# Will this change to a Trainium2 kernel pass its check?

The kernel runs 3 model parts in a row (bertb, ebf, cerebras) on the 8 cores of one Trainium2 chip. It is written with Tile and Bass and kept as a source tree under src/, which a build step joins into one file. The check builds it, runs it in the instruction-level simulator with the race detector on, and compares the outputs with a reference. The source before the change passes.

## The change

~~~diff
--- a/src/common/features.py
+++ b/src/common/features.py
@@ -10,7 +10,7 @@
         done = {(self.filled, tiles): reads, (self.emptied, tiles): [*reads, *(b[:] for b in self.banks)]}
         for end, tile in writes.items():
             done.setdefault((self.emptied, end), []).append(tile)
-        with self.ctx.tc.tile_critical(name="features", sync_engine=nc.scalar.engine, done=done):
+        with self.ctx.tc.tile_critical(name="features", sync_engine=nc.tensor.engine, done=done):
             section = SimpleNamespace(ins=self.ctx.tc.active_crit_inst)
             for m in range(tiles):
                 if m >= ring:
--- a/src/ebf/plan.py
+++ b/src/ebf/plan.py
@@ -32,9 +32,9 @@
         Buf("e.hq", (KT, 8 * Q), "e.x", "e.qkv"),
         Buf("e.hg", (KT, WIN), "e.x", "e.in"),
         *(Buf(f"e.both{half}", (m, WIN), "e.in", "e.conv") for half in range(2)),
-        Buf("e.kT", (2, T), "e.qkv", "e.att"),
-        Buf("e.qT", (HEADS, 8 * Q), "e.qkv", "e.att"),
-        Buf("e.v", (T // 128, HEADS, 128), "e.qkv", "e.att"),
+        Buf("e.kT", (2, T), "e.in", "e.att"),
+        Buf("e.qT", (HEADS, 8 * Q), "e.in", "e.att"),
+        Buf("e.v", (T // 128, HEADS, 128), "e.in", "e.att"),
         *(Buf(f"e.p{i}", (T,), "e.att", "e.att", parts=TILE) for i in range(4)),
         *(Buf(f"e.pT{i}", (T // 128, 8 * Q), "e.att", "e.att") for i in range(2)),
         Buf("e.peak", (4,), "e.att", "e.att", F32),
--- a/src/schedule.py
+++ b/src/schedule.py
@@ -52,8 +52,9 @@
     b_proj.run(ctx, "A")
     b_ffn.down(ctx, "B")
     stage(ctx)
+    b_ffn.up(ctx, "A")
     e_norm.gather(ctx, ctx.mem["b.yB"])
-    b_ffn.up(ctx, "A")
+    stage(ctx)
     b_ffn.down(ctx, "A")
     stage(ctx)
 def ebf(ctx):
@@ -66,6 +67,7 @@
     e_norm.all_tokens(ctx)
     e_local.expand(ctx, 1)
     e_local.center(ctx)
+    stage(ctx)
     last = e_local.expand(ctx, 0)
     norms.tables(ctx, last)
     normed = e_local.normalize(ctx)
~~~

## Review

The change touches the sync engine of a critical section, three buffer lifetimes and the stage order. What do the lines of src/common/features.py around the section do with semaphores and engines?

~~~text
$ cat -n src/common/features.py | sed -n '1,80p'
1	from types import SimpleNamespace
2	from src.common.matmul import accumulate
3	from src.common.types import P
4	class Features:
5	    def __init__(self, ctx, name, tiles, width, banks):
6	        self.ctx, self.tiles, self.banks = ctx, tiles, [ctx.mem.bank(b, (P, width)) for b in banks]
7	        self.filled, self.emptied = (ctx.tc.alloc_semaphore(f"{name}_{s}") for s in ("filled", "emptied"))
8	    def run(self, terms, act, reads, writes):
9	        nc, tiles, ring = self.ctx.nc, self.tiles, len(self.banks)
10	        done = {(self.filled, tiles): reads, (self.emptied, tiles): [*reads, *(b[:] for b in self.banks)]}
11	        for end, tile in writes.items():
12	            done.setdefault((self.emptied, end), []).append(tile)
13	        with self.ctx.tc.tile_critical(name="features", sync_engine=nc.scalar.engine, done=done):
14	            section = SimpleNamespace(ins=self.ctx.tc.active_crit_inst)
15	            for m in range(tiles):
16	                if m >= ring:
17	                    nc.tensor.wait_ge(self.emptied, m - ring + 1)
18	                accumulate(nc, self.banks[m % ring][:], terms(m)).then_inc(self.filled, 1)
19	            for m in range(tiles):
20	                nc.scalar.wait_ge(self.filled, m + 1)
21	                act(m, self.banks[m % ring][:]).then_inc(self.emptied, 1)
22	        return section
~~~

The section has tensor waiting on emptied and scalar waiting on filled, with both counts in the done map and a sync engine named at line 13. What does src/schedule.py order before and after the moved lines?

~~~text
$ cat -n src/schedule.py | sed -n '1,80p'
1	from contextlib import ExitStack
2	from src.bertb import attention as b_att, ffn as b_ffn, loads as b_loads, output as b_out, plan as b_plan, proj as b_proj, qkv as b_qkv
3	from src.cerebras import attention as c_att, ffn as c_ffn, loads as c_loads, norm as c_norm, pick as c_pick, plan as c_plan, proj as c_proj, qkv as c_qkv
4	from src.common import consts, norms
5	from src.common.arena import Arena
6	from src.common.context import Ctx
7	from src.common.order import stage
8	from src.common.stream import Stream
9	from src.ebf import attention as e_att, consts as e_consts, ffn as e_ffn, loads as e_loads, local as e_local, merge as e_merge, norm as e_norm, plan as e_plan, qkv as e_qkv
10	STAGES = (*b_plan.STAGES, *e_plan.STAGES, *c_plan.STAGES)
11	def buffers():
12	    return [*consts.buffers(STAGES[0], STAGES[-1]), *b_plan.buffers(), *e_plan.buffers(), *c_plan.buffers()]
13	def run(tc, ins, outs):
14	    with ExitStack() as stack:
15	        mem = Arena(tc, stack, buffers(), STAGES)
16	        ctx = Ctx(tc, {k: v[:] for k, v in ins.items()}, [o[:] for o in outs], mem, tc.nc.partition_id())
17	        ctx.stream = Stream(ctx)
18	        ctx.consts = consts.Consts(ctx)
19	        bert(ctx)
20	        ebf(ctx)
21	        cerebras(ctx)
22	def bert(ctx):
23	    b_loads.first(ctx)
24	    b_qkv.prepare(ctx)
25	    b_loads.second(ctx)
26	    e_loads.vectors(ctx)
27	    c_loads.vectors(ctx)
28	    ctx.share["b.cols"].convert(ctx, "act")
29	    norms.tables(ctx)
30	    b_loads.third(ctx)
31	    e_loads.w_in(ctx, 1)
32	    b_qkv.run(ctx)
33	    stage(ctx)
34	    b_att.run(ctx)
35	    stage(ctx)
36	    for part in "BA":
37	        b_proj.send(ctx, part)
38	    stage(ctx)
39	    for name in ("e.cols", "t.cols", "c.cols"):
40	        ctx.share[name].convert(ctx)
41	    e_consts.early(ctx)
42	    e_consts.edges_of_gathered(ctx)
43	    stage(ctx)
44	    landed = b_proj.arrived(ctx, "A")
45	    e_loads.w_in(ctx, 0, landed)
46	    e_loads.projections(ctx, landed)
47	    e_loads.output(ctx, landed)
48	    b_proj.run(ctx, "B")
49	    stage(ctx)
50	    b_ffn.up(ctx, "B")
51	    stage(ctx)
52	    b_proj.run(ctx, "A")
53	    b_ffn.down(ctx, "B")
54	    stage(ctx)
55	    e_norm.gather(ctx, ctx.mem["b.yB"])
56	    b_ffn.up(ctx, "A")
57	    b_ffn.down(ctx, "A")
58	    stage(ctx)
59	def ebf(ctx):
60	    e_norm.own_window(ctx)
61	    landed = e_norm.edges(ctx)
62	    e_qkv.prepare(ctx)
63	    e_loads.bias(ctx, landed)
64	    e_loads.merge(ctx, landed)
65	    e_loads.ffn(ctx, landed)
66	    e_norm.all_tokens(ctx)
67	    e_local.expand(ctx, 1)
68	    e_local.center(ctx)
69	    last = e_local.expand(ctx, 0)
70	    norms.tables(ctx, last)
71	    normed = e_local.normalize(ctx)
72	    e_qkv.run(ctx)
73	    stage(ctx)
74	    e_consts.local_diagonals(ctx, normed)
75	    e_att.run(ctx)
76	    stage(ctx)
77	    e_att.send(ctx)
78	    e_consts.merge_diagonals(ctx)
79	    e_local.convolve(ctx)
80	    e_local.project(ctx)
~~~

In ebf, expand, center, expand, tables and normalize stand before e_qkv.run with no stage between; the new stage falls after center. Which buffers of src/ebf/plan.py are declared, with which first and last stage names?

~~~text
$ cat -n src/ebf/plan.py | sed -n '1,80p'
1	from src.common.arena import Buf
2	from src.common.types import F32
3	from src.ebf.config import D, GATE, HEADS, KT, MERGE_TAPS, MUP, OWN, PAIR, Q, T, TAPS, TILE, TILES, WIN
4	STAGES = ("e.x", "e.in", "e.qkv", "e.att", "e.conv", "e.mix", "e.merge", "e.up", "e.down")
5	def buffers():
6	    m = GATE // 128
7	    out = [
8	        Buf("e.raw", (112,), "b.in", "b.mix"),
9	        Buf("e.cols", (112,), "b.in", "e.down", F32),
10	        Buf("t.raw", (120,), "b.in", "b.mix"),
11	        Buf("t.cols", (120,), "b.in", "e.conv", F32),
12	        Buf("e.diag", (TAPS * m, 128), "e.att", "e.conv"),
13	        Buf("e.diag3", (MERGE_TAPS * m, 128), "e.conv", "e.merge"),
14	        Buf("e.flip", (TILE,), "b.in", "e.att"),
15	        Buf("e.mask", (WIN + 8 * OWN,), "b.in", "e.merge"),
16	        Buf("e.bias", (HEADS, TILES, T), "e.x", "e.att", parts=TILE),
17	        *(Buf(f"e.w{n}", (KT, HEADS * 64), "b.mix", "e.att") for n in "qkv"),
18	        Buf("e.rows", (2, D), "b.in", "e.down", parts=1),
19	        Buf("e.bv", (HEADS * 64,), "b.in", "e.att"),
20	        Buf("e.win1", (KT, GATE), "b.qkv", "e.in"),
21	        Buf("e.win0", (KT, GATE), "b.mix", "e.in"),
22	        Buf("e.wo", (8, D), "e.x", "e.mix"),
23	        Buf("e.wout", (m, D), "b.mix", "e.conv"),
24	        Buf("e.wmerge", (m, D), "e.x", "e.merge"),
25	        Buf("e.wmup", (KT, MUP), "e.x", "e.up"),
26	        Buf("e.wmdown", (MUP // 128, D), "e.x", "e.down"),
27	        Buf("e.xn", (D,), "b.down", "e.x", parts=OWN),
28	        Buf("e.xnT", (KT, OWN), "b.down", "e.in"),
29	        Buf("e.xh", (10, KT, OWN), "b.mix", "e.in"),
30	        Buf("e.edge", (KT, 8), "e.x", "e.x"),
31	        Buf("e.ha", (KT, T), "e.x", "e.att"),
32	        Buf("e.hq", (KT, 8 * Q), "e.x", "e.qkv"),
33	        Buf("e.hg", (KT, WIN), "e.x", "e.in"),
34	        *(Buf(f"e.both{half}", (m, WIN), "e.in", "e.conv") for half in range(2)),
35	        Buf("e.kT", (2, T), "e.qkv", "e.att"),
36	        Buf("e.qT", (HEADS, 8 * Q), "e.qkv", "e.att"),
37	        Buf("e.v", (T // 128, HEADS, 128), "e.qkv", "e.att"),
38	        *(Buf(f"e.p{i}", (T,), "e.att", "e.att", parts=TILE) for i in range(4)),
39	        *(Buf(f"e.pT{i}", (T // 128, 8 * Q), "e.att", "e.att") for i in range(2)),
40	        Buf("e.peak", (4,), "e.att", "e.att", F32),
41	        *(Buf(f"e.{n}", (8 * Q,), "e.att", "e.att", F32, parts=64) for n in ("log", "inv")),
42	        Buf("e.mix", (8, 2, Q), "e.att", "e.merge"),
43	        Buf("e.got", (8, 2, Q), "e.att", "e.mix"),
44	        Buf("e.cen", (m, WIN), "e.in", "e.conv"),
45	        Buf("e.sq", (m, WIN), "e.in", "e.qkv"),
46	        Buf("e.rstd", (WIN,), "e.qkv", "e.qkv"),
47	        Buf("e.var", (WIN,), "e.qkv", "e.qkv", F32),
48	        Buf("e.z", (m, PAIR), "e.conv", "e.conv"),
49	        Buf("e.pair", (2 * KT, PAIR), "e.conv", "e.merge"),
50	        Buf("e.sum", (2 * KT, OWN), "e.merge", "e.merge"),
51	        Buf("e.hid", (MUP // 128, OWN), "e.up", "e.down"),
52	        Buf("e.hT", (KT, OWN), "e.merge", "e.up"),
53	        Buf("e.h", (D,), "e.merge", "e.up", parts=OWN),
54	        Buf("e.r", (D,), "e.merge", "e.down", F32, parts=OWN),
55	        Buf("e.t", (D,), "e.merge", "e.merge", F32, parts=OWN),
56	        Buf("e.y", (2, D), "e.down", "c.up", parts=OWN),
57	        Buf("e.small", (16,), "b.down", "e.down", F32, parts=OWN),
58	    ]
59	    return out + [Buf(f"e.{n}", (D,), "e.x", "e.merge", parts=OWN) for n in ("gm", "bm")]
~~~

The plan gives first and last stage names for each Buf. How does src/common/arena.py turn these names into addresses and pools, and what guards a reuse of bytes?

~~~text
$ cat -n src/common/arena.py | sed -n '1,80p'
1	from dataclasses import dataclass
2	from random import Random
3	from src.common.types import BF16, F32, P, size_of
4	SBUF_BYTES = 212_800
5	BANK_BYTES = 2048
6	TRIES = 400
7	BANKS = 8
8	@dataclass(frozen=True)
9	class Buf:
10	    name: str
11	    free: tuple
12	    first: str
13	    last: str
14	    dtype: object = BF16
15	    parts: int = P
16	    @property
17	    def nbytes(self):
18	        n = size_of(self.dtype)
19	        for f in self.free:
20	            n *= f
21	        return -(-n // 32) * 32
22	def assign(bufs, stages):
23	    at = {s: i for i, s in enumerate(stages)}
24	    spans = {b.name: (at[b.first], at[b.last]) for b in bufs}
25	    assert len(spans) == len(bufs) and all(a <= b for a, b in spans.values())
26	    order, dice, worst = sorted(bufs, key=lambda b: (-b.nbytes, b.name)), Random(1), None
27	    for _ in range(TRIES):
28	        offsets, worst = _place(order, spans)
29	        if worst is None:
30	            return offsets
31	        order.remove(worst)
32	        order.insert(dice.randrange(max(1, len(order) // 2)), worst)
33	    raise AssertionError(f"arena: {worst.name} ({worst.nbytes} B) does not fit in {worst.first}..{worst.last}")
34	def _place(order, spans):
35	    placed, offsets = [], {}
36	    for b in order:
37	        first, last = spans[b.name]
38	        spot = 0
39	        for low, high, a, z in sorted(placed):
40	            if a <= last and first <= z:
41	                if spot + b.nbytes <= low:
42	                    break
43	                spot = max(spot, high)
44	        if spot + b.nbytes > SBUF_BYTES:
45	            return None, b
46	        placed.append((spot, spot + b.nbytes, first, last))
47	        offsets[b.name] = spot
48	    return offsets, None
49	class Arena:
50	    def __init__(self, tc, stack, bufs, stages):
51	        self.offsets = assign(bufs, stages)
52	        self.bufs = {b.name: b for b in bufs}
53	        self.sbuf = stack.enter_context(tc.sbuf_pool(name="arena", bufs=1))
54	        self.psum = stack.enter_context(tc.psum_pool(name="banks", bufs=1))
55	        self.tiles, self.count = {}, 0
56	    def __getitem__(self, name):
57	        if name not in self.tiles:
58	            b = self.bufs[name]
59	            self.tiles[name] = self.sbuf.tile([b.parts, *b.free], b.dtype, name=name.replace(".", "_"), offset=self.offsets[name])
60	        return self.tiles[name]
61	    def fresh(self, name):
62	        self.tiles.pop(name, None)
63	        return self[name]
64	    def bank(self, first, shape, dtype=F32):
65	        self.count += 1
66	        return self.psum.tile(list(shape), dtype, name=f"bank{first}_{self.count}", offset=first * BANK_BYTES)
67	class Ring:
68	    def __init__(self, arena, slots):
69	        self.arena, self.slots, self.turn = arena, list(slots), 0
70	    def next(self, *shape, dtype=F32):
71	        slot = self.slots[self.turn % len(self.slots)]
72	        self.turn += 1
73	        return self.arena.fresh(slot) if isinstance(slot, str) else self.arena.bank(slot, shape, dtype)
~~~

The features section names sync_engine at line 13 of src/common/features.py. Which lines of docs describe tile_critical, sync_engine, the done map and explicit offsets?

~~~text
$ grep -rnE 'tile_critical|sync_engine|no_sync_barrier|offset=|done=|critical section' docs
(library or docs, not printed)
~~~

The new stage falls after center. What do expand, center and normalize of src/ebf/local.py read and write, and in what program order?

~~~text
$ cat -n src/ebf/local.py | sed -n '1,80p'
1	import concourse.bass as bass
2	from src.common import evac
3	from src.common.arena import Ring
4	from src.common.features import Features
5	from src.common.matmul import accumulate
6	from src.common.types import AF, ALU, P
7	from src.common.views import broadcast, tile_of
8	from src.ebf.config import D, GATE, HALO, KT, OWN, PAIR, TAPS, WIN
9	M = GATE // P
10	def expand(ctx, half):
11	    nc, mem, cols = ctx.nc, ctx.mem, ctx.share["e.cols"]
12	    w, x, out, key = mem[f"e.win{half}"], mem["e.hg"], mem[f"e.both{half}"], "b_in_value" if half else "b_in"
13	    terms = lambda m: [(tile_of(w[:, k, :], m, M), x[:, k, :]) for k in range(KT)]
14	    act = lambda m, ps: nc.scalar.activation(out[:, m, :], ps, AF.Gelu_apprx_tanh, bias=cols.col(key, m), scale=1.0)
15	    return Features(ctx, f"e_in{half}", M, WIN, (4, 5, 6)).run(terms, act, [w[:], x[:], cols.cols[:]], {M: out[:]})
16	def center(ctx):
17	    nc, mem = ctx.nc, ctx.mem
18	    val, cen, sq = mem["e.both1"], mem["e.cen"], mem["e.sq"]
19	    ps = mem.bank(7, (P, WIN))
20	    accumulate(nc, ps[:], ((ctx.consts.ones[:], val[:, m, :]) for m in range(M)))
21	    nc.vector.scalar_tensor_tensor(out=cen[:], in0=broadcast(ps[:], 1, M), scalar=-1.0 / GATE, in1=val[:], op0=ALU.mult, op1=ALU.add)
22	    nc.vector.tensor_tensor(out=sq[:], in0=cen[:], in1=cen[:], op=ALU.mult)
23	def normalize(ctx):
24	    nc, mem, cols = ctx.nc, ctx.mem, ctx.share["e.cols"]
25	    cen, sq, rstd, var = mem["e.cen"], mem["e.sq"], mem["e.rstd"], mem["e.var"]
26	    ps = mem.bank(7, (P, WIN))
27	    accumulate(nc, ps[:], ((ctx.consts.ones[:], sq[:, m, :]) for m in range(M)))
28	    nc.scalar.activation(var[:], ps[:], AF.Ln, bias=ctx.consts.eps[:], scale=1.0 / GATE)
29	    nc.scalar.activation(rstd[:], var[:], AF.Exp, scale=-0.5)
30	    nc.vector.tensor_tensor(out=cen[:], in0=cen[:], in1=broadcast(rstd[:], 1, M), op=ALU.mult)
31	    for m in range(M):
32	        nc.vector.tensor_scalar(out=cen[:, m, :], in0=cen[:, m, :], scalar1=cols.col("g_s", m), scalar2=cols.col("b_s", m), op0=ALU.mult, op1=ALU.add)
33	    edges(ctx, cen, 0, HALO)
34	    return edges(ctx, cen, WIN - HALO, HALO)
35	def edges(ctx, t, start, n, at=None):
36	    mask = ctx.mem["e.mask"][:, bass.ds(ctx.pid * OWN + (start if at is None else at), n)]
37	    part = t[:, :, start : start + n]
38	    return ctx.nc.vector.tensor_tensor(out=part, in0=part, in1=broadcast(mask, 1, part.shape[1]), op=ALU.mult)
39	def convolve(ctx):
40	    nc, mem = ctx.nc, ctx.mem
41	    ring, z, diag = Ring(mem, (6, 7)), mem["e.z"], mem["e.diag"]
42	    for m0 in range(0, M, 4):
43	        ps = ring.next(P, 4, PAIR)
44	        for i in range(4):
45	            accumulate(nc, ps[:, i, :], ((diag[:, j * M + m0 + i, :], mem["e.cen"][:, m0 + i, j : j + PAIR]) for j in range(TAPS)))
46	        gate = mem["e.both0"][:, m0 : m0 + 4, HALO - 1 : HALO - 1 + PAIR]
47	        nc.vector.tensor_tensor(out=z[:, m0 : m0 + 4, :], in0=ps[:], in1=gate, op=ALU.mult)
48	def project(ctx):
49	    nc, mem, cols = ctx.nc, ctx.mem, ctx.share["e.cols"]
50	    ring = Ring(mem, (6, 7))
51	    for m in range(D // P):
52	        ps = ring.next(P, PAIR)
53	        accumulate(nc, ps[:], ((tile_of(mem["e.wout"][:, k, :], m, KT), mem["e.z"][:, k, :]) for k in range(M)))
54	        evac.add_bias(nc, ("act", "dve")[m % 2], mem["e.pair"][:, KT + m, :], ps[:], cols.col("b_out", m))
~~~

e.kT, e.qT and e.v now claim an arena address from stage e.in on. Which code in src/ebf/qkv.py first opens and writes them, and with which banks and engines?

~~~text
$ cat -n src/ebf/qkv.py | sed -n '1,80p'
1	from src.common import evac
2	from src.common.arena import Ring
3	from src.common.attention import Values
4	from src.common.matmul import accumulate, chunks
5	from src.common.types import P
6	from src.common.views import broadcast
7	from src.ebf.config import HEADS, KT, Q, T
8	def prepare(ctx):
9	    ctx.nc.gpsimd.memset(ctx.mem["e.qT"][:], 0.0)
10	    ctx.nc.gpsimd.memset(ctx.mem["e.kT"][64:, 1, :], 0.0)
11	    ctx.nc.gpsimd.memset(ctx.mem["e.v"][:, :, :, 64:], 1.0)
12	def run(ctx):
13	    nc, mem, cols = ctx.nc, ctx.mem, ctx.share["e.cols"]
14	    acc = Ring(mem, (0, 1, 2, 3))
15	    for name, src, pieces in (("q", mem["e.hq"], ((0, 8 * Q),)), ("k", mem["e.ha"], chunks(T, 384))):
16	        w = mem[f"e.w{name}"]
17	        for start, n in pieces:
18	            for slot, parts in ((0, P), (1, 64)):
19	                ps = acc.next(P, 400)
20	                accumulate(nc, ps[:parts, :n], ((w[:, k, slot * P : slot * P + parts], src[:, k, start : start + n]) for k in range(KT)))
21	                if name == "k":
22	                    evac.add_bias(nc, "act", mem["e.kT"][:parts, slot, start : start + n], ps[:parts, :n], cols.col(f"k{slot}", 0, parts))
23	                    continue
24	                for base in range(0, parts, 64):
25	                    out = mem["e.qT"][base : base + 64, 2 * slot + base // 64, :]
26	                    evac.add_bias(nc, "dve", out, ps[base : base + 64, :n], cols.col(f"q{slot}", 0, 64, base), 0.125)
27	def values(ctx):
28	    mem = ctx.mem
29	    tile = lambda t: [(mem["e.ha"][:, k, t * P : (t + 1) * P], mem["e.wv"][:, k, :]) for k in range(KT)]
30	    v, bias = mem["e.v"], mem["e.bv"][:].rearrange("p (h e) -> p h e", e=64)
31	    pairs = range(0, T // P, 2)
32	    out = [v[:, t : t + 2, :, :64] for t in pairs]
33	    return Values([[tile(t), tile(t + 1)] for t in pairs], out, broadcast(bias, 1, 2), [mem["e.ha"][:], mem["e.wv"][:], mem["e.bv"][:]])
~~~

The docs search pointed to lines 118 to 179 of programming-models/02-tile.md for sections with done. What do those lines say sync_engine does, at entry and at exit, when done is given?

~~~text
$ cat -n docs/trainium-docs/programming-models/02-tile.md | sed -n '117,182p'
(library or docs, not printed)
~~~

e_qkv.prepare memsets e.qT and parts of e.kT and e.v before the first expand is traced. The arena packs by stage names and the three buffers now start at e.in. Which other buffers does src/bertb/plan.py place, and until which stage, so that sizes and overlaps can be worked out?

~~~text
$ cat -n src/bertb/plan.py | sed -n '1,70p'
1	from src.bertb.config import A, A_TOKENS, B, B_TOKENS, D, FF, GROUP, HEADS, KT, T
2	from src.common.arena import Buf
3	from src.common.types import F32
4	STAGES = ("b.in", "b.qkv", "b.att", "b.mix", "b.up", "b.down")
5	def buffers():
6	    out = [
7	        *(Buf(f"b.x{part}{half}", (m // 2, D), "b.in", "b.qkv") for half in range(2) for part, m in GROUP.items()),
8	        Buf("b.xT", (KT, T), "b.in", "b.att"),
9	        *(Buf(f"b.w{n}", (KT, HEADS * 64), "b.in", "b.att") for n in "qkv"),
10	        Buf("b.bv", (HEADS * 64,), "b.in", "b.att"),
11	        Buf("b.raw", (32,), "b.in", "b.qkv"),
12	        Buf("b.cols", (32,), "b.in", "b.down", F32),
13	        Buf("b.rows", (2, D), "b.in", "b.down", parts=1),
14	        Buf("b.kT", (HEADS, T), "b.qkv", "b.att"),
15	        Buf("b.qT", (HEADS, T // 2), "b.qkv", "b.att"),
16	        Buf("b.v", (T // 128, HEADS, 128), "b.qkv", "b.att"),
17	        *(Buf(f"b.pT{i}", (T // 128, 384), "b.att", "b.att") for i in range(2)),
18	        Buf("b.part", (2, 3, 3), "b.att", "b.att", F32),
19	        Buf("b.top", (2, 3), "b.att", "b.att"),
20	        *(Buf(f"b.{n}", (384,), "b.att", "b.att", F32, parts=64) for n in ("log", "inv")),
21	        Buf("b.wo", (8, D), "b.in", "b.up"),
22	        Buf("b.mark", (1,), "b.mix", "b.mix"),
23	        Buf("b.wup", (KT, FF), "b.in", "b.down"),
24	        Buf("b.wdown", (FF // 128, D), "b.in", "b.down"),
25	        *(Buf(f"b.{n}", (D,), "b.in", "b.up", parts=B) for n in ("ga", "ba")),
26	        *(Buf(f"b.{n}", (D,), "b.in", "b.down", parts=B) for n in ("gm", "bm")),
27	    ]
28	    for part, tokens, own in (("A", A_TOKENS, A), ("B", B_TOKENS, B)):
29	        late = "b.down" if part == "A" else "b.up"
30	        out += [
31	            Buf(f"b.mix{part}", (8, 2, own // 2), "b.att", "b.up"),
32	            Buf(f"b.got{part}", (2, 8, own // 2), "b.att", "b.up"),
33	            Buf(f"b.own{part}", (D,), "b.in", "b.up", parts=own),
34	            Buf(f"b.r{part}", (D,), "b.mix", late, F32, parts=own),
35	            Buf(f"b.h{part}", (D,), "b.mix", "b.up", parts=own),
36	            Buf(f"b.x1T{part}", (KT, own), "b.mix", late),
37	            *(Buf(f"b.hid{part}{i}", (FF // 256, own), late, late) for i in range(2)),
38	            Buf(f"b.y{part}", (D,), late, "c.x", parts=own),
39	            Buf(f"b.small{part}", (16,), "b.mix", late, F32, parts=own),
40	        ]
41	    return out
~~~

Widened lifetimes need the sizes of every buffer. Which values do the config files of src give for T, KT, Q, WIN, GATE, HEADS and the others?

~~~text
$ grep -rnE '^[A-Z_, ]+ = ' src
src/ebf/config.py:1:T, D, FF, GATE, MUP = 768, 768, 3072, 1536, 1536
src/ebf/config.py:2:HEADS, HD = 3, 64
src/ebf/config.py:3:KT = D // 128
src/ebf/config.py:4:OWN = 96
src/ebf/config.py:5:GROUP = 6
src/ebf/config.py:6:HALO = 4
src/ebf/config.py:7:WIN = OWN + 2 * HALO
src/ebf/config.py:8:PAIR = OWN + 2
src/ebf/config.py:9:Q = 49
src/ebf/config.py:10:TILE = 2 * Q
src/ebf/config.py:11:TILES = 4
src/ebf/config.py:12:XH = 828
src/ebf/config.py:13:TAPS, MERGE_TAPS = 7, 3
src/ebf/config.py:14:SHARD = ("core_a", "core_b")
src/ebf/merge.py:9:M = GATE // P
src/ebf/plan.py:4:STAGES = ("e.x", "e.in", "e.qkv", "e.att", "e.conv", "e.mix", "e.merge", "e.up", "e.down")
src/ebf/ffn.py:7:M = MUP // P
src/ebf/loads.py:6:PADDED = 1540
src/ebf/local.py:9:M = GATE // P
src/schedule.py:10:STAGES = (*b_plan.STAGES, *e_plan.STAGES, *c_plan.STAGES)
src/common/arena.py:4:SBUF_BYTES = 212_800
src/common/arena.py:5:BANK_BYTES = 2048
src/common/arena.py:6:TRIES = 400
src/common/arena.py:7:BANKS = 8
src/common/stream.py:2:RING = 12
src/common/evac.py:2:ADD = ALU.add
src/common/attention.py:5:ENGINES = ("dve", "act")
src/common/types.py:4:ALU = mybir.AluOpType
src/common/types.py:5:AF = mybir.ActivationFunctionType
src/common/types.py:6:AX = mybir.AxisListType
src/common/types.py:7:P = 128
src/common/types.py:8:CORES = 8
src/common/types.py:9:ALL_CORES = [list(range(CORES))]
src/common/types.py:10:EPS = 1e-05
src/common/attention_twice.py:21:    RING = 3
src/common/attention_twice.py:22:    LEAD = 2
src/common/attention_twice.py:23:    SLOTS = ((3, 4), (5, 6))
src/common/norms.py:3:CHUNK = 384
src/cerebras/config.py:1:T, D, FF, HALF = 256, 1536, 6144, 768
src/cerebras/config.py:2:HD = 128
(71 lines in all)
~~~

The arena keeps buffers of the third network too. Which Buf lines does src/cerebras/plan.py hold, and from which stage do they start?

~~~text
$ grep -rnE 'Buf\(' src/cerebras/plan.py
7:        *(Buf(f"c.w{n}", (KT, 256), "e.conv", "c.qkv") for n in "qkv"),
8:        Buf("c.wup", (KT, HM * 128), "e.conv", "c.up"),
9:        Buf("c.wo", (KT, COLS), "e.mix", "c.proj"),
10:        Buf("c.wdown", (HM, D), "e.mix", "c.down"),
11:        Buf("c.raw", (64,), "b.in", "b.mix"),
12:        Buf("c.cols", (64,), "b.in", "c.up", F32),
13:        Buf("c.bv", (256,), "e.mix", "c.qkv"),
14:        Buf("c.rows", (2, COLS), "b.in", "c.out", parts=1),
15:        Buf("c.mask", (384,), "e.mix", "c.att"),
16:        Buf("c.xn", (768,), "e.down", "c.x", parts=OWN),
17:        Buf("c.xnT", (KH, OWN), "e.down", "c.qkv"),
18:        Buf("c.xh", (8, KH, OWN), "e.conv", "c.x"),
19:        Buf("c.hT", (KT, SLOTS * OWN), "c.x", "c.qkv"),
20:        Buf("c.kT", (2, T), "c.qkv", "c.att"),
21:        Buf("c.qT", (2, T), "c.qkv", "c.att"),
22:        Buf("c.v", (TILES, 2, 128), "c.qkv", "c.att"),
23:        *(Buf(f"c.p{i}", (T,), "c.att", "c.att") for i in range(3)),
24:        *(Buf(f"c.pT{i}", (TILES, 128), "c.att", "c.att") for i in range(3)),
25:        *(Buf(f"c.peak{i}", (3,), "c.att", "c.att", F32) for i in range(3)),
26:        Buf("c.mix", (3, 128), "c.att", "c.norm"),
27:        Buf("c.got", (8, 3, 128), "c.x", "c.proj"),
28:        Buf("c.x3", (8, COLS), "e.conv", "c.proj", parts=OWN),
29:        Buf("c.pick", (2 * 128 + OWN,), "e.merge", "c.proj", parts=OWN),
30:        Buf("c.res", (TILES, COLS), "c.proj", "c.out", F32),
31:        Buf("c.pack", (TILES, PACK), "c.proj", "c.up", F32),
32:        Buf("c.all", (8, TILES, PACK), "c.x", "c.norm", F32),
33:        Buf("c.small", (TILES, 2), "c.norm", "c.norm", F32),
34:        Buf("c.x2", (TILES, D), "c.norm", "c.norm"),
35:        Buf("c.h2T", (KT, T), "c.norm", "c.up"),
36:        Buf("c.hid", (HM, T), "c.up", "c.down"),
37:        Buf("c.part", (TILES, D), "c.down", "c.out"),
38:        *(Buf(f"c.sums{t}", (8, COLS), "c.x", "c.out") for t in range(TILES)),
39:        *(Buf(f"c.y{t}", (COLS,), "c.out", "c.out") for t in range(TILES)),
40:        *(Buf(f"c.ys{t}", (D,), "c.x", "c.out") for t in range(TILES)),
~~~

Which buffers does src/common/consts.py declare over all stages, adding to the load in each stage?

~~~text
$ cat -n src/common/consts.py | sed -n '1,60p'
1	from src.common.arena import Buf
2	from src.common.types import ALU, EPS, F32, P
3	def buffers(first, last):
4	    return [Buf("k.ident", (P,), first, last), Buf("k.ones", (P,), first, last),
5	            Buf("k.power", (1,), first, last, F32), Buf("k.eps", (1,), first, last, F32), Buf("k.zeros", (4,), first, last)]
6	class Consts:
7	    def __init__(self, ctx):
8	        nc, mem = ctx.nc, ctx.mem
9	        self.ident, self.ones = mem["k.ident"], mem["k.ones"]
10	        nc.gpsimd.memset(self.ident[:], 0.0)
11	        nc.gpsimd.affine_select(out=self.ident[:], in_=self.ident[:], compare_op=ALU.not_equal, fill=1.0, base=0, pattern=[[-1, P]], channel_multiplier=1)
12	        nc.vector.memset(self.ones[:], 1.0)
13	        self.eps, self.zeros, self.power = mem["k.eps"], mem["k.zeros"], mem["k.power"]
14	        nc.vector.memset(self.power[:], -0.5)
15	        nc.vector.memset(self.eps[:], EPS)
16	        nc.vector.memset(self.zeros[:], 0.0)
~~~

The cycle hazard is weighed as closed, while the arena search at e.in stays open. Does the check accept the changed kernel?

## Verdict

1. The change alters the sync engine of the Features section, moves b_ffn.up A ahead of the gather, adds two stages, and starts e.kT, e.qT and e.v at e.in.
2. Engine: features.py lines 10 to 21 give done for reads, banks and writes, and PE is in the body. The semaphores and the waits in the body are unchanged.
3. Cycle: e_qkv.prepare writes e.qT, e.kT and e.v before the new stage, while expand 0 reads e.win0 and e.hg after it. With first stage e.qkv they could share bytes and form a cycle; with e.in the arena keeps them apart. The buffers e.cen, e.sq and e.both1 start at e.in as well.
4. Memory is the heaviest risk. The three add 3072 + 2368 + 4608 = 10048 bytes at e.in. By the plan sizes the stage then holds about 210304 of 212800 bytes.
5. The sum fits, but whether the 400 tries find a packing was not worked out and stays open. It likely packs, since a buffer that fails is put back at a random place in the first half of the order.
6. Likely outcome: the kernel passes.

Forecast: passes.

## The check

~~~text
tile_stack_bertb_ebf_cerebras.py: 46 modules, 1746 lines
Relative error of output 0 in the simulator: 2.595e-03
Relative error of output 1 in the simulator: 4.678e-03
Relative error of output 2 in the simulator: 5.329e-03
1 passed
~~~

## What the pass rests on

The check passed, so the arena found a packing with the three buffers live from e.in. The lines did not show which bytes they would share otherwise. Does the kernel still build when their first stage goes back to e.qkv while the new stage stays?

The first stage e.in of e.kT, e.qT and e.v keeps their bytes apart from e.win0 and e.hg. e_qkv.prepare writes the three with memsets traced before the new stage, and expand 0 reads e.win0 and e.hg after it. With first stage e.qkv the arena may lay them on those bytes. The memset must then wait for a read that the barrier places later, while the barrier stands behind the memset. Tile's scheduler should likely report a deadlock at the build.

~~~diff
--- a/src/ebf/plan.py
+++ b/src/ebf/plan.py
@@ -32,9 +32,9 @@
         Buf("e.hq", (KT, 8 * Q), "e.x", "e.qkv"),
         Buf("e.hg", (KT, WIN), "e.x", "e.in"),
         *(Buf(f"e.both{half}", (m, WIN), "e.in", "e.conv") for half in range(2)),
-        Buf("e.kT", (2, T), "e.in", "e.att"),
-        Buf("e.qT", (HEADS, 8 * Q), "e.in", "e.att"),
-        Buf("e.v", (T // 128, HEADS, 128), "e.in", "e.att"),
+        Buf("e.kT", (2, T), "e.qkv", "e.att"),
+        Buf("e.qT", (HEADS, 8 * Q), "e.qkv", "e.att"),
+        Buf("e.v", (T // 128, HEADS, 128), "e.qkv", "e.att"),
         *(Buf(f"e.p{i}", (T,), "e.att", "e.att", parts=TILE) for i in range(4)),
         *(Buf(f"e.pT{i}", (T // 128, 8 * Q), "e.att", "e.att") for i in range(2)),
         Buf("e.peak", (4,), "e.att", "e.att", F32),
~~~

Deadlock at the build: Tile's scheduler likely finds a memset of e.kT, e.qT or e.v waiting for a tile slot of e.win0 or e.hg across the new stage.

~~~text
tile_stack_bertb_ebf_cerebras.py: 46 modules, 1746 lines
E   concourse.bass_interp.DeadlockException: Deadlock detected!
E   Tile e_qT_1822 (needed by I-1823, InstMemset from src/ebf/qkv.py:9) is waiting for a slot of tag 'offset=152416 bytes=2368 bufs=1 align_bytes=32' of pool 'arena' (bufs=1); live tiles on the bytes of that tag's free slots: e_win0_1112.
E   Tile e_v_1826 (needed by I-1827, InstMemset from src/ebf/qkv.py:11) is waiting for a slot of tag 'offset=147808 bytes=4608 bufs=1 align_bytes=32' of pool 'arena' (bufs=1); live tiles on the bytes of that tag's free slots: e_hg_1809, e_win0_1112.
E   If tiles on the same bytes must be live at the same time, give one of them other bytes, for example with offset= or a larger ring window.
Core 0 deadlocked waiting for tile slot e_qT_1822 (space=SB, bytes=303104, tag=Some("offset=152416 bytes=2368 bufs=1 align_bytes=32_arena_95")) in I-1823
Core 0 deadlocked waiting for tile slot e_v_1826 (space=SB, bytes=589824, tag=Some("offset=147808 bytes=4608 bufs=1 align_bytes=32_arena_95")) in I-1827
(cores stuck: [0]; every core's waits and its program are in check.log)
1 failed
~~~

## Why

In src/ebf/plan.py the change starts e.kT, e.qT and e.v at e.in, so src/common/arena.py keeps them off the bytes of e.win0 and e.hg, which last until e.in. e_qkv.prepare memsets the three before the new stage of ebf; expand 0 reads e.win0 and e.hg after it. With the three back at e.qkv and the rest kept, the build deadlocked: the memset of e_qT waited for bytes of e_win0, that of e_v for bytes of e_hg and e_win0. No run isolates the sync_engine, the changes in bert or the new ebf stage alone. To carry away: the build failed where memsets traced before the new stage needed bytes of e.win0 and e.hg, read after it; it passed with that stage and separate bytes, and, before the change, with the e.qkv lifetimes and no such stage.

Read before the verdict: src/common/features.py:1-80, src/schedule.py:1-80, src/ebf/plan.py:1-80, src/common/arena.py:1-80, src/ebf/local.py:1-80, src/ebf/qkv.py:1-80, docs/trainium-docs/programming-models/02-tile.md:117-182, src/bertb/plan.py:1-70, src/common/consts.py:1-60.
